# Will this change to a Trainium2 kernel pass its check?

The kernel runs 3 model parts in a row (olmo, olmoed, whisper) on the 8 cores of one Trainium2 chip. It is written with Tile and Bass and kept as a source tree under src/, which a build step joins into one file. The check builds it, runs it in the instruction-level simulator with the race detector on, and compares the outputs with a reference. The source before the change passes.

## The change

~~~diff
--- a/src/common/handover.py
+++ b/src/common/handover.py
@@ -11,7 +11,7 @@
     add = lambda m: k.nc.vector.tensor_tensor(out=x[rows, w * m : w * (m + 1)], in0=halves[rows, m], in1=halves[rows, die + m], op=ALU.add)
     return [add(m) for m in ms]
 def store_slots(k, out, slots, queue=None):
-    store(k, out.rearrange("(r t) (b c) -> (t b) r c", r=CORES, b=8), slots, queue)
+    return store(k, out.rearrange("(r t) (b c) -> (t b) r c", r=CORES, b=8), slots, queue)
 def store(k, out, rows, queue=None):
-    (queue or k.nc.scalar).dma_start(out=out, in_=rows)
+    return (queue or k.nc.scalar).dma_start(out=out, in_=rows)
 
--- a/src/olmo/ffn.py
+++ b/src/olmo/ffn.py
@@ -40,16 +40,16 @@
         p.wait(nc.gpsimd, "summed", 1)
 def down_sum(k, ps, i, n, ms):
     hidden = lambda m: k.hT[i][m // 2][:, m % 2]
-    weight = lambda m: k.wd[m // 2][:, m % 2, 512 * n : 512 * (n + 1)]
+    weight = lambda m: k.wd[m][:, 512 * n : 512 * (n + 1)]
     contract(k, ps[:], hidden, weight, ms, ms[0] == 0, ms[-1] == FT - 1)
 def down_copy(k, ps, i, n, copy):
     copy(k.part[i][n][:], ps[:])
     k.ex.send(k.part_all[i][:, 512 * n : 512 * (n + 1)], k.part[i][n][:], f"part{i}", rearrange="R (S t) f -> S (R t) f")
 def down_by_arrival(k, i, banks, copies):
     ps = [k.bank(b, [P, 512], F32, "dn") for b in banks]
-    for q in range(FT // 2):
+    for m in range(FT):
         for n in range(4):
-            down_sum(k, ps[n], i, n, range(2 * q, 2 * q + 2))
+            down_sum(k, ps[n], i, n, range(m, m + 1))
     for n in range(4):
         down_copy(k, ps[n], i, n, copies[n])
 def down_units(k, i, banks, copies):
--- a/src/olmo/loads.py
+++ b/src/olmo/loads.py
@@ -2,7 +2,7 @@
 from src.common.place import own
 from src.common.rope import angle_load
 from src.common.stream import Load, as_row
-from src.olmo.config import CW, D, E, F, KT, NT, TOK
+from src.olmo.config import CW, D, E, F, FT, KT, NT, TOK
 from src.olmo.plan import DEPTH
 def gain_load(k):
     k.tile("gain_row", [1, 3, CW], area="rows")
@@ -34,9 +34,9 @@
             k.gu_loads.append(Load((t, views[j][:, lo:hi, :, :])))
             for r in range(lo, hi):
                 k.wgu[j, r], k.wgu_tile[j, r] = t[:, r - lo, :, :], t
-    k.wd = [k.tile(f"wd{q}", [P, 2, D], area="down") for q in range(4)]
+    k.wd = [k.tile(f"wd{m}", [P, D], area="down") for m in range(FT)]
     src = k.ins["w_down"].rearrange("(k p) n -> p k n", p=P)
-    k.down_loads = [Load((t, t[:, j], src[:, 2 * q + j, :])) for q, t in enumerate(k.wd) for j in range(2)]
+    k.down_loads = [Load((t, src[:, m, :])) for m, t in enumerate(k.wd)]
 def load_own_rows(k):
     rows = k.ins["x"].rearrange("(i r) d -> r i d", i=NT)[own(k, TOK), :, :]
     k.stream.now(k.tile("xown", [P, NT, CW])[:], rows.rearrange("t i (b c) -> (t b) i c", b=8), k.nc.scalar)
--- a/src/olmo/stages.py
+++ b/src/olmo/stages.py
@@ -119,15 +119,15 @@
     y_norm(k, 1)
     y_part(k, 1)
     gate_up_open(k, 1)
-    gate_up(k, 1, range(0, 1))
+    gate_up(k, 1, range(0, 3))
     square_rows(k, fold_partials(k, 0, 1), 0)
     own_sums(k, 0, 0)
     own_rows(k, 0)
-    gate_up(k, 1, (1,))
+    gate_up(k, 1, (3,))
     norm_and_add(k, 0, 2, k.tile("rows0", [P, CW])[:])
     rows_to_all(k, k.rows0[:], next_x)
     sent = k.ex.let_go(k.rows0[0:1, 0:1])
-    gate_up(k, 1, range(2, 9))
+    gate_up(k, 1, range(4, 9))
     for t in range(9, 14):
         k.fill.add(gate_up, k, 1, (t,))
     k.fill.add(second_hidden, k)
--- a/src/olmoed/loads.py
+++ b/src/olmoed/loads.py
@@ -1,6 +1,7 @@
 from src.common.rope import angle_load
 from src.common.stream import Load, as_row, by_partition
-from src.olmoed.config import D, DC, DT, F, HL, KT, X, XC, XT
+from src.olmoed.config import D, DC, DT, HL, X, XC, XT
+from src.olmoed.plan import DOWN_AT, GATE_UP_AT
 def small_load(k):
     ins = k.ins
     k.maps("w", "wd")
@@ -21,22 +22,21 @@
         shape = list(src.shape)[1:]
         out.append(Load((k.tile(name, shape, area=area, at=None if at is None else at + step * n), src[n])))
     return out
-def gate_up_loads(k, c, names, experts=range(XC)):
+def gate_up_loads(k, c, name, experts=range(XC)):
     loads = []
-    for n in names:
-        for e in experts:
-            src = k.ins[n][e].rearrange("(b p j) f -> b p j f", b=4, j=4)[2 * c : 2 * c + 2]
-            tiles = [f"{n}{e}_{2 * c + h}" for h in range(2)]
-            loads += block_loads(k, tiles, src, f"gu{c}", 8 * e + 32 * (n == "w_up"), 4)
-            k.w |= {(n, e, 2 * c + h): getattr(k, t) for h, t in enumerate(tiles)}
+    for e in experts:
+        src = k.ins[name][e].rearrange("(b p j) f -> b p j f", b=4, j=4)[2 * c : 2 * c + 2]
+        tiles = [f"{name}{e}_{2 * c + h}" for h in range(2)]
+        loads += block_loads(k, tiles, src, *GATE_UP_AT[name, c][e], 4)
+        k.w |= {(name, e, 2 * c + h): getattr(k, t) for h, t in enumerate(tiles)}
     return loads
 def down_loads(k):
     loads = []
-    for x in range(XT):
+    for x, (area, at) in enumerate(DOWN_AT):
         src = by_partition(k.ins["w_down"][x])
         n = 4 if x < XT - 1 else 2
         for i in range(0, 4, n):
-            t = k.tile(f"wd{x}_{i}", [128, n, DT], area="gu0", at=4 * x + i)
+            t = k.tile(f"wd{x}_{i}", [128, n, DT], area=area, at=at + i)
             loads.append(Load((t, src[:, i : i + n])))
             for j in range(n):
                 k.wd[x, i + j] = t[:, j]
@@ -52,7 +52,9 @@
 def attention_loads(k):
     return [x for n in ("w_q", "w_k", "w_v") for x in head_loads(k, n)] + out_loads(k)
 def expert_loads(k):
-    return gate_up_loads(k, 0, ("w_gate",), (2, 3)) + gate_up_loads(k, 1, ("w_up",), (0, 1, 2))
+    return gate_up_loads(k, 0, "w_gate", (2, 3, 0, 1))
+def more_expert_loads(k):
+    return gate_up_loads(k, 0, "w_up") + gate_up_loads(k, 1, "w_up", (0, 1))
 def late_expert_loads(k):
-    return gate_up_loads(k, 0, ("w_gate",), (0, 1)) + gate_up_loads(k, 1, ("w_up",), (3,)) + gate_up_loads(k, 1, ("w_gate",))
+    return gate_up_loads(k, 1, "w_gate") + gate_up_loads(k, 1, "w_up", (2, 3))
 
--- a/src/olmoed/plan.py
+++ b/src/olmoed/plan.py
@@ -4,11 +4,12 @@
 from src.olmo.plan import flat
 from src.olmoed.config import DT, F, T, TEAM
 AREAS = {
-    "gu0": Span("low"),
+    "low": Span("low"),
+    "mid": Span("mid"),
     "attn": Span("high"),
-    "gu1": Span("mid", 0, 64, over=("attn",)),
+    "high": Span("high", over=("attn",)),
     "const": Span("const", 5.75, 2.25),
-    "early": Span("low", 0, 16, over=("gu0",)),
+    "early": Span("low", 0, 16, over=("low",)),
     "xT": Span("turn", 0, 4),
     "junk": Span("turn", 12, 4),
     "rows": Span("turn", 20, 4),
@@ -23,6 +24,13 @@
     "late": Span("rest", 26, 12.75, over=("out", "over_b")),
     "cols": Span("rest", 38.75, 1),
 }
+GATE_UP_AT = {
+    ("w_gate", 0): (("high", 0), ("high", 8), ("low", 16), ("low", 24)),
+    ("w_up", 0): (("low", 32), ("low", 40), ("low", 48), ("low", 56)),
+    ("w_gate", 1): (("mid", 0), ("mid", 8), ("mid", 16), ("mid", 24)),
+    ("w_up", 1): (("high", 16), ("high", 24), ("low", 0), ("low", 8)),
+}
+DOWN_AT = [("low", 16 + 4 * x) for x in range(12)] + [("high", 4 * x) for x in range(4)]
 TURN = (0, 1, 2, 3)
 TURN_LATER = (4, 0, 1, 2, 3)
 BANK = {"warm": 5, "sums0": 6, "sums1": 7}
--- a/src/olmoed/stages.py
+++ b/src/olmoed/stages.py
@@ -6,7 +6,7 @@
 from src.olmoed.config import DC, F, T
 from src.olmoed.constants import own_tokens, spread_expert_gain, spread_gates, spread_input_gain
 from src.olmoed.experts import exchange_hidden, gate_up_half, gather_tokens, hidden, token_rms
-from src.olmoed.loads import down_loads, expert_loads, gate_up_loads, late_expert_loads
+from src.olmoed.loads import down_loads, expert_loads, late_expert_loads, more_expert_loads
 from src.olmoed.plan import TURN_LATER
 from src.olmoed.outproj import send_partial_rows, send_residual_rows
 from src.olmoed.qkv import input_rms, project, transpose_x
@@ -33,24 +33,25 @@
     k.fill.emit(2)
     raw_scores(k)
     k.stream(expert_loads(k))
-    k.fill.emit(3)
+    k.fill.emit(4)
+    k.banks.take_turns(TURN_LATER)
     norm_factors(k)
     attend(k)
 def partial_rows(k):
-    sent = send_partial_rows(k)
-    k.fill.emit(1)
-    k.banks.take_turns(TURN_LATER)
-    k.stream(gate_up_loads(k, 0, ("w_up",)), behind=sent)
+    send_partial_rows(k)
+    k.stream(more_expert_loads(k))
     k.fill.emit(4)
     spread_gates(k)
     spread_expert_gain(k)
     assign_slots(k)
+    k.fill.emit(1)
     slots_on_partitions(k)
+    k.fill.emit(1)
     count_tokens(k)
+def finished_rows(k):
+    send_residual_rows(k)
     k.fill.drain()
     k.stream(late_expert_loads(k))
-def finished_rows(k):
-    send_residual_rows(k)
 def experts(k):
     keep_warm(k, 10, "warm")
     gather_tokens(k)
--- a/src/schedule.py
+++ b/src/schedule.py
@@ -1,5 +1,6 @@
 from src.common.handover import add_halves, store, store_slots, sums_to_all, sums_to_rank0
 from src.common.isa import P
+from src.common.order import follow
 from src.olmo import plan as olmo_plan
 from src.olmo import stages as olmo_stages
 from src.olmo.config import D
@@ -61,9 +62,13 @@
     with whisper.ex.phase(whisper_plan.PHASE, whisper_stages.receive_buffers(whisper)):
         whisper_stages.self_attention_half(whisper)
         whisper_stages.cross_attention_half(whisper)
-        store(olmo, olmo.out[0:P, :], olmoed.x[:], whisper.nc.sync)
-        store_slots(olmo, olmo.out[P:, :], olmo.out_all, whisper.nc.sync)
-        store(olmoed, olmoed.out[:, :], whisper.x[:], whisper.nc.sync)
-        whisper_stages.last_half(whisper)
+        whisper_stages.last_norm(whisper)
+        stores = [
+            store(olmo, olmo.out[0:P, :], olmoed.x[:], whisper.nc.sync),
+            store_slots(olmo, olmo.out[P:, :], olmo.out_all, whisper.nc.sync),
+            store(olmoed, olmoed.out[:, :], whisper.x[:], whisper.nc.sync),
+        ]
+        follow(whisper.tc, stores[0].ins, whisper.gates["ln_m"], "stores behind an exchange")
+        whisper_stages.last_product(whisper)
     store(whisper, whisper.out[:, :], whisper.recf[:].rearrange("t r c -> t (r c)"), whisper.nc.sync)
 
--- a/src/whisper/stages.py
+++ b/src/whisper/stages.py
@@ -51,6 +51,8 @@
     k.stream(down_loads(k), behind=k.gates["maxima"])
     cross_attention(k, diag)
     cross_output(k)
-def last_half(k):
-    mlp(k, ln_gathered(k, k.rec2, k.gb_m, k.c.ident[0:T, 0:T], "m"))
+def last_norm(k):
+    k.hT_m = ln_gathered(k, k.rec2, k.gb_m, k.c.ident[0:T, 0:T], "m")
+def last_product(k):
+    mlp(k, k.hT_m)
 
~~~

## Review

No result stands before this one. The change moves expert weight tiles in src/olmoed/plan.py and re-times streams. How does the olmoed plan place its areas, banks and turns before the change?

~~~text
$ cat -n src/olmoed/plan.py | sed -n '1,70p'
1	from src.common.arena import Span
2	from src.common.exchange import Phase
3	from src.common.isa import CORES
4	from src.olmo.plan import flat
5	from src.olmoed.config import DT, F, T, TEAM
6	AREAS = {
7	    "gu0": Span("low"),
8	    "attn": Span("high"),
9	    "gu1": Span("mid", 0, 64, over=("attn",)),
10	    "const": Span("const", 5.75, 2.25),
11	    "early": Span("low", 0, 16, over=("gu0",)),
12	    "xT": Span("turn", 0, 4),
13	    "junk": Span("turn", 12, 4),
14	    "rows": Span("turn", 20, 4),
15	    "hidden": Span("turn", 0, 12, over=("xT",)),
16	    "over_a": Span("turn", 12, over=("junk", "rows")),
17	    "over_c": Span("turn", 0, 12, over=("xT", "hidden")),
18	    "tail": Span("turn", 12, over=("junk", "rows", "over_a")),
19	    "x": Span("rest", 0, 4),
20	    "slots": Span("rest", 22.5, 3.5),
21	    "out": Span("rest", 26, 4),
22	    "over_b": Span("rest", 26, 12.75, over=("out",)),
23	    "late": Span("rest", 26, 12.75, over=("out", "over_b")),
24	    "cols": Span("rest", 38.75, 1),
25	}
26	TURN = (0, 1, 2, 3)
27	TURN_LATER = (4, 0, 1, 2, 3)
28	BANK = {"warm": 5, "sums0": 6, "sums1": 7}
29	def receive(k, before):
30	    k.st_every = before.ssq_all[0]
31	    k.parts, k.x2, k.x2_tile = flat(before.y_all1), flat(before.mix_all0), before.mix_all0
32	    k.hid_all = k.parts.rearrange("p (r f) -> p r f", r=TEAM)
33	OVERFLOW = Phase("over_c", {"over_every": ([128, CORES, F],)}, sets=("over",))
34	SUMS = Phase("hidden", {"halves": ([T, CORES, DT],)}, sets=("y", "y_rest"))
~~~

The plan shows the old areas: gu0 on low, attn on high, gu1 on mid of 64 over attn. How do Span and the arena resolve area bytes and the over tuple?

~~~text
$ cat -n src/common/arena.py | sed -n '1,80p'
1	from itertools import combinations, cycle
2	from typing import NamedTuple
3	from concourse import mybir
4	from src.common.isa import BF, F32, PSUM
5	KIB = 1024
6	ZONES = {"low": (0, 64), "mid": (64, 32), "high": (96, 32), "turn": (128, 32), "const": (160, 8), "rest": (168, 39.75)}
7	BANK_BYTES = 2048
8	class Span(NamedTuple):
9	    zone: str
10	    lo: float = 0
11	    size: float | None = None
12	    over: tuple = ()
13	    def range(self):
14	        start, whole = ZONES[self.zone]
15	        first = int((start + self.lo) * KIB)
16	        return first, first + int((whole - self.lo if self.size is None else self.size) * KIB)
17	def check_areas(layer, spans):
18	    for m, n in combinations(spans, 2):
19	        (a, b), (c, d) = spans[m].range(), spans[n].range()
20	        assert b <= c or d <= a or m in spans[n].over or n in spans[m].over, f"{layer}: areas {m} and {n} share bytes"
21	class Area:
22	    def __init__(self, pool, name, span):
23	        self.pool, self.name, self.places = pool, name, {}
24	        self.lo, self.hi = span.range()
25	        self.next = self.lo
26	    def tile(self, name, shape, dtype=BF, at=None):
27	        size = mybir.dt.size(dtype)
28	        for n in shape[1:]:
29	            size *= n
30	        size = -(-size // 32) * 32
31	        if at is not None:
32	            offset = self.lo + int(at * KIB)
33	        else:
34	            offset, room = self.places.setdefault(name, (self.next, size))
35	            assert size <= room, f"{name}: the first tile of this name was smaller"
36	            self.next = max(self.next, offset + room)
37	        assert self.lo <= offset and offset + size <= self.hi, f"{name}: area {self.name} is {offset + size - self.hi} bytes too small"
38	        return self.pool.tile(shape, dtype, name=name, tag=f"{name}_{offset}", offset=offset)
39	class Arena:
40	    def __init__(self, tc, stack):
41	        self.sbuf = stack.enter_context(tc.tile_pool(name="arena", bufs=1))
42	        self.psum = stack.enter_context(tc.tile_pool(name="banks", bufs=1, space=PSUM))
43	    def areas(self, layer, spans):
44	        check_areas(layer, spans)
45	        return {name: Area(self.sbuf, f"{layer}.{name}", span) for name, span in spans.items()}
46	    def bank(self, i, shape, dtype=F32, name="ps"):
47	        return self.psum.tile(shape, dtype, name=f"{name}_b{i}", tag=f"{name}_b{i}", offset=BANK_BYTES * i)
48	class Banks:
49	    def __init__(self, arena, names, turn):
50	        self.arena, self.names, self.turn = arena, names, cycle(turn)
51	    def tile(self, at, shape, dtype=F32, name="ps"):
52	        return self.arena.bank(self.names.get(at, at), shape, dtype, name)
53	    def next(self, shape, dtype=F32):
54	        return self.arena.bank(next(self.turn), shape, dtype)
55	    def take_turns(self, turn):
56	        self.turn = cycle(turn)
~~~

In which order do the stages of the olmoed part load, compute and exchange?

~~~text
$ cat -n src/olmoed/stages.py | sed -n '1,80p'
1	from src.common.isa import F32
2	from src.common.products import keep_warm
3	from src.olmoed.attention import (
4	    attend, norm_factors, raw_scores, rotation_tables, row_sum, send_row_sums, turn_heads, value_rows,
5	)
6	from src.olmoed.config import DC, F, T
7	from src.olmoed.constants import own_tokens, spread_expert_gain, spread_gates, spread_input_gain
8	from src.olmoed.experts import exchange_hidden, gate_up_half, gather_tokens, hidden, token_rms
9	from src.olmoed.loads import down_loads, expert_loads, gate_up_loads, late_expert_loads
10	from src.olmoed.plan import TURN_LATER
11	from src.olmoed.outproj import send_partial_rows, send_residual_rows
12	from src.olmoed.qkv import input_rms, project, transpose_x
13	from src.olmoed.routing import assign_slots, count_tokens, slot_scales, slots_on_partitions
14	WAIT_UP = 8
15	def prepare(k):
16	    own_tokens(k)
17	    spread_input_gain(k)
18	    rotation_tables(k)
19	    k.tile("st", [T, 2], F32, "early")
20	    k.maps("qk")
21	def attention(k):
22	    transpose_x(k)
23	    input_rms(k)
24	    k.ps_qk, k.ps_v = [k.turn([T, DC]) for _ in range(2)], k.turn([T, DC])
25	    for i, w in enumerate((k.w_q, k.w_k)):
26	        project(k, k.ps_qk[i][:], w)
27	        row_sum(k, i)
28	    send_row_sums(k)
29	    for i in range(2):
30	        turn_heads(k, i)
31	    project(k, k.ps_v[:], k.w_v)
32	    value_rows(k)
33	    k.fill.emit(2)
34	    raw_scores(k)
35	    k.stream(expert_loads(k))
36	    k.fill.emit(3)
37	    norm_factors(k)
38	    attend(k)
39	def partial_rows(k):
40	    sent = send_partial_rows(k)
41	    k.fill.emit(1)
42	    k.banks.take_turns(TURN_LATER)
43	    k.stream(gate_up_loads(k, 0, ("w_up",)), behind=sent)
44	    k.fill.emit(4)
45	    spread_gates(k)
46	    spread_expert_gain(k)
47	    assign_slots(k)
48	    slots_on_partitions(k)
49	    count_tokens(k)
50	    k.fill.drain()
51	    k.stream(late_expert_loads(k))
52	def finished_rows(k):
53	    send_residual_rows(k)
54	def experts(k):
55	    keep_warm(k, 10, "warm")
56	    gather_tokens(k)
57	    token_rms(k)
58	    k.ps_g, k.ps_u = k.turn([128, F]), k.turn([128, F])
59	    k.ps_last = [k.turn([128, F // 2]) for _ in range(2)]
60	    gate_up_half(k, 0)
61	    k.stream(down_loads(k))
62	    slot_scales(k)
63	    gate_up_half(k, 1, wait=WAIT_UP)
64	    hidden(k)
65	    exchange_hidden(k)
66	    keep_warm(k, 46, "warm")
~~~

In which order does the schedule interleave the stages of the three models?

~~~text
$ cat -n src/schedule.py | sed -n '1,75p'
1	from src.common.handover import add_halves, store, store_slots, sums_to_all, sums_to_rank0
2	from src.common.isa import P
3	from src.olmo import plan as olmo_plan
4	from src.olmo import stages as olmo_stages
5	from src.olmo.config import D
6	from src.olmoed import loads as olmoed_loads
7	from src.olmoed import plan as olmoed_plan
8	from src.olmoed import stages as olmoed_stages
9	from src.olmoed.constants import constants as olmoed_constants
10	from src.olmoed.down import down
11	from src.olmoed.overflow import overflow
12	from src.whisper import loads as whisper_loads
13	from src.whisper import plan as whisper_plan
14	from src.whisper import stages as whisper_stages
15	from src.whisper.config import T as TEXT
16	def run(olmo, olmoed, whisper):
17	    olmoed.tile("x", [P, D], area="x")
18	    run_olmo(olmo, olmoed)
19	    run_olmoed(olmo, olmoed, whisper)
20	    run_whisper(olmo, olmoed, whisper)
21	def run_olmo(olmo, olmoed):
22	    with olmo.ex.phase(olmo_plan.PHASE, [*olmo_plan.PHASE.tiles(olmo), olmoed.x]):
23	        olmo_stages.start(olmo)
24	        olmo_stages.queries_and_keys(olmo)
25	        olmo_stages.attention(olmo)
26	        olmo_stages.output_projection(olmo)
27	        olmoed_constants(olmoed)
28	        olmoed.stream([olmoed_loads.small_load(olmoed)])
29	        olmo_stages.hidden(olmo)
30	        loads = olmoed_loads.attention_loads(olmoed)
31	        sent = olmo_stages.first_sums(olmo)
32	        olmoed.stream(loads[:3], behind=sent)
33	        sent = olmo_stages.first_rows(olmo, olmoed.x)
34	        olmoed.stream(loads[3:], behind=sent)
35	        olmoed.fill = olmo.fill
36	        olmoed_plan.receive(olmoed, olmo)
37	        olmoed_stages.prepare(olmoed)
38	        olmoed_stages.attention(olmoed)
39	        olmoed_stages.partial_rows(olmoed)
40	        olmoed.stream(olmoed_loads.late_expert_loads(olmoed))
41	        olmoed_stages.finished_rows(olmoed)
42	        olmo_stages.last_rows(olmo)
43	        olmoed_stages.experts(olmoed)
44	def run_olmoed(olmo, olmoed, whisper):
45	    overflow(olmoed)
46	    shared = olmoed_plan.SUMS.tiles(olmoed)
47	    olmoed.nc.gpsimd.memset(olmoed.halves[TEXT:, 1:], 0.0)
48	    with olmoed.ex.phase(olmoed_plan.SUMS, shared):
49	        whisper_stages.prepare(whisper)
50	        whisper.stream(whisper_loads.first_loads(whisper))
51	        down(olmoed)
52	        sums_to_all(olmoed, olmoed.y, olmoed.halves, TEXT)
53	        whisper_stages.start(whisper)
54	        whisper.tile("x", [P, D], area="x")
55	        *_, first = add_halves(olmoed, olmoed.halves, whisper.x, range(3), slice(0, TEXT))
56	        whisper.stream(whisper_loads.input_loads(whisper), behind=first)
57	        sums_to_rank0(olmoed, olmoed.y, olmoed.halves, TEXT)
58	    add_halves(olmoed, olmoed.halves, whisper.x, (3,), slice(0, TEXT))
59	    add_halves(olmoed, olmoed.halves, whisper.x, range(4), slice(TEXT, P))
60	def run_whisper(olmo, olmoed, whisper):
61	    with whisper.ex.phase(whisper_plan.PHASE, whisper_stages.receive_buffers(whisper)):
62	        whisper_stages.self_attention_half(whisper)
63	        whisper_stages.cross_attention_half(whisper)
64	        store(olmo, olmo.out[0:P, :], olmoed.x[:], whisper.nc.sync)
65	        store_slots(olmo, olmo.out[P:, :], olmo.out_all, whisper.nc.sync)
66	        store(olmoed, olmoed.out[:, :], whisper.x[:], whisper.nc.sync)
67	        whisper_stages.last_half(whisper)
68	    store(whisper, whisper.out[:, :], whisper.recf[:].rearrange("t r c -> t (r c)"), whisper.nc.sync)
~~~

The area offsets of olmo decide which olmo tiles lie under the expert loads. What spans does the olmo plan hold?

~~~text
$ cat -n src/olmo/plan.py | sed -n '1,50p'
1	from src.common.arena import Span
2	from src.common.exchange import Phase
3	from src.common.isa import BF, CORES, F32, P
4	from src.olmo.config import CW, H, YW
5	AREAS = {
6	    "gate_up": Span("low"),
7	    "attn": Span("mid", 0, 12),
8	    "down": Span("mid", over=("attn",)),
9	    "x": Span("high", 0, 8),
10	    "xT": Span("high", 8, 8),
11	    "rope": Span("high", 16, 14),
12	    "rows": Span("high", 30, 2),
13	    "over": Span("turn"),
14	    "const": Span("const", 4.5, 1.25),
15	    "recv": Span("rest", 4, 18.5),
16	    "small": Span("rest", 30),
17	}
18	GU_BANKS = ((0, 1, 2, 3), (4, 5, 6, 7))
19	PHASE = Phase(
20	    "recv",
21	    {
22	        "y_all0": ([P, CORES, YW], F32),
23	        "y_all1": ([P, CORES, YW], F32),
24	        "y_own0": ([P, YW], F32),
25	        "y_own1": ([P, YW], F32),
26	        "ssq_all0": ([2 * CORES, P], F32),
27	        "ssq_all1": ([2 * CORES, P], F32),
28	        "mix_all1": ([P, CORES, H, P],),
29	        "mix_all0": ([P, CORES, H, P],),
30	    },
31	    sets=("ssq0", "ssq1", "mix0", "mix1"),
32	    reuse={
33	        "y0": "ssq0", "sums": "ssq0", "rows1": "ssq0", "y1": "ssq1", "part1": "ssq1",
34	        "part0": "mix0", "parts": "mix0", "hidden": "mix0", "x": "mix1", "x2": "mix1",
35	    },
36	)
37	def flat(t):
38	    t = t[:].rearrange("p r c -> p (r c)").bitcast(BF) if len(t.shape) == 3 else t[:].rearrange("p r h t -> p (r h t)")
39	    return t[:, 0 : CORES * CW]
40	def receive_again(k):
41	    k.part_all = [flat(k.mix_all0), flat(k.y_all0)]
42	    k.out_all = k.mix_all1[:].rearrange("p r h t -> p r (h t)")
43	DEPTH = 4
~~~

Tiles are made through tile_pool with explicit offsets. What do the docs say about reads of tiles whose bytes were given to a later tile?

~~~text
$ grep -rnE '[Oo]verlap|releas|deadlock|same bytes|stale' docs
(library or docs, not printed)
~~~

Line 167 of docs/SKILL.md names a documented case for pool.tile with an offset. Where do the docs explain what a placed tile does to tiles on the same bytes?

~~~text
$ grep -rnE 'pool\.tile\(.*offset|placed|offset=N' docs
(library or docs, not printed)
~~~

Docs lines point to docs/trainium-docs/programming-models/02-tile.md lines 48 to 56. What happens to a later read of the earlier tile?

~~~text
$ cat -n docs/trainium-docs/programming-models/02-tile.md | sed -n '40,85p'
(library or docs, not printed)
~~~

The docs page says that a placed tile's first write waits for the last use of tiles written earlier on its bytes. Which whisper areas and phase tiles lie where the moved stores read?

~~~text
$ grep -rnE . src/whisper/plan.py
1:from src.common.arena import Span
2:from src.common.exchange import Phase
3:from src.common.isa import F32
4:from src.whisper.config import COLS, GH, HALF, PAD, T
5:AREAS = {
6:    "early": Span("mid", 0, 64),
7:    "later": Span("low"),
8:    "act": Span("turn", 12),
9:    "act_m": Span("turn", 0, 8),
10:    "x": Span("turn", 8, 4),
11:    "const": Span("rest", 4, 4),
12:    "act_c": Span("rest", 8, 14),
13:    "recv": Span("rest", 22),
14:}
15:EARLY = ("w_k", "w_v", "w_q", "w_ck", "w_cq", "w_o")
16:BANK = {"k0": 0, "k1": 1, "k2": 2, "t0": 3, "S0": 4, "S0a": 4, "S0b": 5, "S1": 6, "S1a": 6, "S1b": 7}
17:PHASE = Phase(
18:    "recv",
19:    {
20:        **{name: ([128, n * (8 * HALF + PAD)],) for name, n in (("recs_f", 3), ("recmA", 1), ("recmB", 2))},
21:        "rec1": ([T, 8, 86], F32),
22:        "mrec": ([T, GH], F32),
23:        "orec": ([128, GH, HALF],),
24:        "rec2": ([T, 8, 86], F32),
25:        "recd0": ([T, 8, COLS // 2],),
26:        "recd1": ([T, 8, COLS // 2],),
27:        "recf": ([T, 8, COLS],),
28:    },
29:    sets=("mix", "x1", "maxima", "outputs", "mixA", "mixB", "x2", "down0", "down1", "rows"),
30:)
31:PLAN = {
32:    "warm0": 26, "warm_a": 3, "qkvw": 4, "e3w": 14, "e4w": 17, "e5w": 2, "ln_m": 4,
33:    "e1": 14, "e2": 18, "ln_c": 3, "cq": 2, "per_pair": 2,
34:    "rescale_at": 5,
35:    "piece": 1280,
36:    "kv_order": "T00 T01 T10 T11 T20 T21 K00 T30 K01 T31 K02 K03 T40 K04 T41 K05 K06 T50 K07 T51 K08 K09 "
37:                "K10 K11 K12 K13 K14 K15 K16 K17 K18 K19 H0 H2 H4 H6 H8 "
38:                "V00 V01 V10 V11 V20 V21 V30 V31 V40 V41 V50 V51",
39:    "v_evac": "AAADDD",
40:}
~~~

DOWN_AT puts four weights in high, which whisper early spans. Does the kernel's build set a manual schedule?

~~~text
$ grep -rnE 'manual_schedule|TileContext|high_priority|tile_critical|gates\[|gates =|add_manual_dep|def let_go|def arrive' src
src/olmoed/routing.py:7:    nc.vector.tensor_scalar(out=mask[:], in0=k.gates[:], scalar1=0.0, scalar2=None, op0=ALU.not_equal)
src/olmoed/routing.py:36:    nc.vector.tensor_copy(out=cols[:, 0:XC], in_=k.gates[:, XT:])
src/olmoed/overflow.py:50:        out=gate[:], in0=k.slot[:, XT:], scalar=float(CAP), in1=k.gates[:, XT:], op0=ALU.is_ge, op1=ALU.mult
src/olmoed/constants.py:35:    for out, at in ((k.gates[:, 0:XT], of_team(k, XT, TEAM)), (k.gates[:, XT:], own(k, XC))):
src/main.py:23:        with tc.manual_schedule():
src/whisper/cross_attn.py:42:    k.gates["maxima"] = nc.vector.tensor_copy(k.mb[:], mloc[:])
src/whisper/stages.py:42:    k.stream(query_loads(k), behind=k.gates["mix"])
src/whisper/stages.py:48:    k.stream(value_loads(k), behind=k.gates["ln_c"])
src/whisper/stages.py:51:    k.stream(down_loads(k), behind=k.gates["maxima"])
src/whisper/self_attn.py:70:    k.gates["mix"] = nc.vector.tensor_tensor(k.mix[:].rearrange("p t b -> p b t"), O[:], rl[:], ALU.mult)
src/whisper/layernorm.py:57:    k.gates["ln_" + tag] = v.bn_aggr(mv[:], rec[:, :, 80:86])
src/common/stream.py:25:        with self.tc.tile_critical(name=name, done=done) as section:
src/common/order.py:6:        self.section = k.tc.tile_critical(name=name, done=self.done)
src/common/order.py:41:    tc.add_manual_dep(later, earlier.ins.name, sync, reason=why)
src/common/exchange.py:43:    def arrive(self, name):
src/common/exchange.py:49:    def let_go(self, *places):
~~~

src/main.py line 23 sets tc.manual_schedule; ln_m is the bn_aggr on DVE at layernorm.py line 57. The stores now wait for ln_m. Does ln_gathered write a tile on bytes that the stores still read?

~~~text
$ cat -n src/whisper/layernorm.py | sed -n '1,80p'
1	from src.common.isa import AF, ALU, BF, F32
2	from src.common.norms import inv_rms
3	from src.common.products import keep_warm, transposes
4	from src.whisper.config import COLS, D, EPS, KT, PAD, T
5	from src.whisper.plan import PLAN
6	EVAC = (("D", (0, 1, 2)), ("A", (3, 4)), ("D", (5, 6, 7)), ("A", (8, 9)))
7	READY = (0, 3, 1, 4, 2, 5, 8, 6, 9, 7)
8	def rstd_of(k, mv, tag):
9	    rstd = k.tile("rstd_" + tag, [T, 1], F32, "const")
10	    inv_rms(k, rstd[:], mv[:, 1:2], EPS)
11	    return rstd
12	def transpose_h(k, h, gb, perm, tag):
13	    nc, (gain, bias) = k.nc, gb
14	    flat = k.tile("hT_" + tag, [128, KT * T + PAD], area="act_m" if tag == "m" else "act")
15	    nc.gpsimd.memset(flat[:, KT * T:], 0.0)
16	    hT = flat[:, 0:KT * T].rearrange("p (k t) -> p k t", k=KT)
17	    views = []
18	    for (_, ks), at in zip(EVAC, ("S0a", "S1a", "S0b", "S1b")):
19	        ps = k.bank(at, [128, len(ks), T], BF, f"tr_{tag}{at}")
20	        views.append(ps)
21	        transposes(k, ps, [h[:, i::KT] for i in ks], perm)
22	    if tag == "c":
23	        k.fill.emit(PLAN["ln_c"])
24	    if tag == "m":
25	        keep_warm(k, PLAN["ln_m"], "t0")
26	    for (eng, ks), ps in zip(EVAC, views):
27	        for n, i in enumerate(ks):
28	            if eng == "D":
29	                nc.vector.tensor_scalar(hT[:, i, :], ps[:, n, :], gain[:, i:i + 1], bias[:, i:i + 1], ALU.mult, ALU.add)
30	            else:
31	                nc.scalar.activation(hT[:, i, :], ps[:, n, :], AF.Identity, bias=bias[:, i:i + 1], scale=gain[:, i:i + 1])
32	    return flat, hT
33	def ln_input(k):
34	    v, x = k.nc.vector, k.x[0:T, 0:D]
35	    st, mv = k.tile("st_a", [T, 4, 6], F32, "const"), k.tile("mv_a", [T, 2], F32, "const")
36	    for i in range(4):
37	        v.bn_stats(st[:, i, :], x[:, 320 * i:320 * (i + 1)])
38	    v.bn_aggr(mv[:], st[:])
39	    rstd = rstd_of(k, mv, "a")
40	    h = k.tile("h_a", [T, D], area="act")
41	    v.tensor_scalar(h[:], x, mv[:, 0:1], rstd[:], ALU.subtract, ALU.mult)
42	    return transpose_h(k, h, k.gb_a, k.perm[:], "a")
43	def residual_payload(k, ps, tag):
44	    pay = k.tile("pay_" + tag, [T, 86], F32, "act_m")
45	    pb = pay[:].bitcast(BF)[:, 0:COLS]
46	    k.nc.vector.tensor_copy(pb, ps)
47	    k.nc.vector.bn_stats(pay[:, 80:86], pb)
48	    return pay
49	def split_residual(k, x, tag):
50	    xb, rest = k.tile("xb_" + tag, [T, COLS], area="act_m"), k.tile("xr_" + tag, [T, COLS], F32, "act_m")
51	    k.nc.gpsimd.tensor_copy(xb[:], x[:])
52	    k.nc.gpsimd.tensor_tensor(rest[:], x[:], xb[:], ALU.subtract)
53	    return xb, rest
54	def ln_gathered(k, rec, gb, perm, tag):
55	    v = k.nc.vector
56	    mv = k.tile("mv_" + tag, [T, 2], F32, "const")
57	    k.gates["ln_" + tag] = v.bn_aggr(mv[:], rec[:, :, 80:86])
58	    rstd = rstd_of(k, mv, tag)
59	    x = rec[:].bitcast(BF)[:, :, 0:COLS]
60	    h = k.tile("h_" + tag, [T, D], area="act_m" if tag == "m" else "act")
61	    v.tensor_scalar(h[:].rearrange("t (r c) -> t r c", r=8), x, mv[:, 0:1], rstd[:], ALU.subtract, ALU.mult)
62	    return transpose_h(k, h, gb, perm, tag)
~~~

Which areas do the whisper activations have?

~~~text
$ grep -rnE 'ROWS|"(act|act_m|act_c|x|const)"' src/whisper
src/whisper/cross_attn.py:27:    mloc = k.tile("mloc", [T, GH], F32, "act")
src/whisper/cross_attn.py:41:    k.tile("mb", [T, GH], area="const")
src/whisper/cross_attn.py:46:    theirs, top, a = k.tile("mb_r", [T, GH], area="const"), k.tile("top", [T, GH], F32, "const"), k.tile("a", [T, GH], F32, "const")
src/whisper/cross_attn.py:54:    A = k.tile("A", [128, GH, T], F32, "act_c")
src/whisper/cross_attn.py:59:    pT = k.tile("pT_c", [128, NKT, GH * T], area="act_c")
src/whisper/cross_attn.py:88:    oth, own = k.tile("oth", [128, GH, HALF], area="act"), k.tile("own", [128, GH, HALF], F32, "act")
src/whisper/cross_attn.py:92:    osum, rl = k.tile("osum", [128, GH, HALF], F32, "act"), k.tile("rl_c", [64, GH, HALF], F32, "act")
src/whisper/cross_attn.py:121:    nc.vector.tensor_tensor(k.tile("x2", [T, COLS], F32, "act_m")[:], yps[0:T, 0:COLS], k.x1r[:], ALU.add)
src/whisper/stages.py:26:    k.side = Side(k, "const")
src/whisper/masks.py:7:    g.tensor_copy(k.tile("maskq", [HALF, T], area="const")[:, 0:HALF], k.c.causal[0:HALF, 0:HALF])
src/whisper/masks.py:8:    triangle(g, k.tile("maskk", [T, HALF], area="const")[:], 0.0, NEG, lower=False)
src/whisper/masks.py:9:    g.memset(k.tile("low", [T, 1], F32, "const")[:], 0.0)
src/whisper/masks.py:11:    g.tensor_scalar(k.tile("nident", [T, T], area="const")[:], k.c.ident[0:T, 0:T], -1.0, None, ALU.mult)
src/whisper/masks.py:14:    g.memset(k.tile("QBs", [128, 3, 2, HALF], area="act")[:], 0.0)
src/whisper/masks.py:15:    k.tile("mix", [128, HALF, 3], area="act")
src/whisper/masks.py:16:    k.tile("mixA", [128, HALF], area="act")
src/whisper/masks.py:17:    g.memset(k.tile("mixB", [128, HALF, 2], area="act")[64:128, :, 1:2], 0.0)
src/whisper/masks.py:18:    g.memset(k.tile("QBf", [128, 6 * T + PAD], area="act")[:], 0.0)
src/whisper/masks.py:24:    k.side.clear_on_second(k.maskk[:], k.low[:], k.tile("keep", [T, 1], F32, "const")[:])
src/whisper/masks.py:26:    swap, ident = k.tile("swap", [T, T], area="const"), k.c.ident
src/whisper/masks.py:29:    k.side.choose(k.tile("perm", [T, T], area="const")[:], ident[0:T, 0:T], swap[:])
src/whisper/masks.py:31:    k.nc.scalar.copy(k.tile("x_own", [T, COLS], area="act")[:], k.x[0:T, own(k, COLS)])
src/whisper/mlp.py:21:    hid = k.tile("hid", [128, 5 * T + PAD], area="act_c")
src/whisper/mlp.py:34:        part = k.tile(f"part{h}", [T, 8, COLS // 2], area="act_c")
src/whisper/plan.py:8:    "act": Span("turn", 12),
src/whisper/plan.py:9:    "act_m": Span("turn", 0, 8),
src/whisper/plan.py:10:    "x": Span("turn", 8, 4),
src/whisper/plan.py:11:    "const": Span("rest", 4, 4),
src/whisper/plan.py:12:    "act_c": Span("rest", 8, 14),
src/whisper/vectors.py:5:ROWS = {"b_k": 320, "b_q": 320, "b_v": 320, "b_o": COLS, "b_co": COLS, "b_down": COLS, "b_cq": 320}
src/whisper/vectors.py:8:    k.row = {n: k.tile("row_" + n, [1, w], area="early") for n, w in ROWS.items()}
src/whisper/vectors.py:32:    gb = k.tile("gbf_" + t, [128, 2 * len(t), KT], F32, "const")
src/whisper/vectors.py:38:    k.nc.vector.tensor_copy(k.tile("vb", [128, 8], F32, "const")[:], ps[:, 0:8])
src/whisper/vectors.py:39:    k.nc.vector.tensor_copy(k.tile("bcv", [128, 12], area="const")[:], ps[:, 8:20])
src/whisper/self_attn.py:18:    kT = k.tile("kT", [128, 3, T], area="act")
src/whisper/self_attn.py:19:    v = k.tile("v", [T, GH + 1, 64], area="act")
src/whisper/self_attn.py:32:    d = k.tile(name, [n, GH, n], area="act")
src/whisper/self_attn.py:46:    nm = k.tile("nm_s", [HALF, GH], F32, "const")
src/whisper/self_attn.py:57:    pT = k.tile("pT_s", [T, GH, HALF], area="act")
src/whisper/self_attn.py:64:    rl = k.tile("rl_s", [128, 3, HALF], F32, "act")
(49 lines in all)
~~~

The printed lines give ln_gathered const and act_m tiles, away from the store sources; GH is not shown. A and pT_c are act_c tiles written before the stores in source order, over the olmo receive area from rest 4. Does the check find a cycle through the new follow?

## Verdict

1. Expert weights move, and the three final stores move behind last_norm, the first one tied to gates ln_m.
2. DOWN_AT covers low 16 to 64 and high 0 to 16, whose c=0 weights are read by gate_up_half(0) before down_loads. Second-half weights lie in mid, high 16 to 32 and low 0 to 16, outside these spans.
3. Whisper early covers mid and high. first_loads precedes down. Whether its first tiles reach high was not computed, so this stays open.
4. Stores: out_all is mix_all1 in olmo recv, rest 4 to 22.5. Whisper act_c is rest 8 to 22 and holds A and pT_c, written in cross_attention_half before the stores in source order. The Tile page makes the first write wait for the last use. If pT_c shares bytes with mix_all1, its write waits for that store. Before, the store had no follow. Now the manual schedule keeps the store behind stores[0] on sync, which waits for ln_m, which needs the cross-attention output and so pT_c. That is a cycle. The exact offsets were not read (YW and GH are unseen), so the overlap is likely, not proven. It weighs most.

Forecast: deadlock.

## The check

~~~text
tile_stack_olmo_olmoed_whisper.py: 49 modules, 2295 lines
E   concourse.bass_interp.DeadlockException: Deadlock detected!
E   Tile A_4426 (needed by I-4427, InstTensorCopy from src/whisper/cross_attn.py:55) is waiting for a slot of tag 'A_185984' of pool 'arena' (bufs=1); live tiles on the bytes of that tag's free slots: mix_all1_117.
E   Tile y2_ps_b3_4604 (needed by I-4605, InstMatmult from src/common/products.py:25) is waiting for a slot of tag 'y2_ps_b3' (without tag= or offset=, a tile's tag is its name) of pool 'banks' (bufs=1); live tiles on the bytes of that tag's free slots: a_ps_b3_4424.
E   If tiles on the same bytes must be live at the same time, give one of them other bytes, for example with offset= or a larger ring window.
Core 0 deadlocked waiting for tile slot A_4426 (space=SB, bytes=245760, tag=Some("A_185984_arena_95")) in I-4427
Core 0 deadlocked waiting for tile slot y2_ps_b3_4604 (space=PSUM, bytes=262144, tag=Some("y2_ps_b3_banks_98")) in I-4605
(cores stuck: [0]; every core's waits and its program are in check.log)
1 failed
~~~

## Finding the cause

The check names A at cross_attn.py line 55 waiting for mix_all1_117, which store_slots reads through out_all. Which lines of the changed source use out_all or mix_all1, so that store_slots is known to be the last reader?

~~~text
$ grep -rnE 'out_all|mix_all1|store_slots|area="over_b"|last_half' src
src/olmoed/overflow.py:39:    hT = k.tile("over_hT", [128, KT, T], area="over_b")
src/olmoed/overflow.py:46:    sum_squares(k, rstd[:], k.x2, k.tile("over_junk", [T, D], area="over_b")[:])
src/olmoed/overflow.py:62:    act, hid = k.tile("over_act", [T, F], F32, "over_b"), k.tile("over_hid", [T, F], area="over_b")
src/olmoed/overflow.py:67:    hidT = k.tile("over_hidT", [128, 4, T], area="over_b")
src/schedule.py:1:from src.common.handover import add_halves, store, store_slots, sums_to_all, sums_to_rank0
src/schedule.py:68:            store_slots(olmo, olmo.out[P:, :], olmo.out_all, whisper.nc.sync),
src/common/handover.py:13:def store_slots(k, out, slots, queue=None):
src/olmo/stages.py:19:    k.mix_all, k.ssq_all = (k.mix_all0, k.mix_all1), (k.ssq_all0, k.ssq_all1)
src/olmo/stages.py:145:    norm_and_add(k, 1, 5, k.out_all[:, 0, :])
src/olmo/stages.py:146:    k.ex.to_rank0(k.out_all, "rows1")
src/olmo/plan.py:28:        "mix_all1": ([P, CORES, H, P],),
src/olmo/plan.py:42:    k.out_all = k.mix_all1[:].rearrange("p r h t -> p r (h t)")
~~~

The check also lists y2_ps_b3 waiting for a_ps_b3, which follows from the blocked A. Which lines of check.log name what waits?

~~~text
$ grep -rnE 'mix_all1|stores behind|waiting for|I-4427|handover.py' check.log
2:Core 0, ins I-4441, InstTensorTensor from src/whisper/cross_attn.py:89 deadlocked waiting for instruction I-4427, InstTensorCopy from src/whisper/cross_attn.py:55 to complete in instruction I-4441
3:Core 0, ins I-4442, BassTileSwitchBlock from src/common/exchange.py:55 deadlocked waiting for instruction I-4441, InstTensorTensor from src/whisper/cross_attn.py:89 to complete in instruction I-4442
4:Core 0, ins I-4571, InstRemoteWaitInc from src/common/exchange.py:35 deadlocked waiting for instruction I-4509, InstRemoteDMAHostgenTriggerAnt from src/common/exchange.py:72 to start in instruction I-4571
5:Core 0, ins I-4571, InstRemoteWaitInc from src/common/exchange.py:35 deadlocked waiting for instruction I-4484, InstRemoteDMAHostgenTriggerAnt from src/common/exchange.py:72 to start in instruction I-4571
6:Core 0, ins I-4571, InstRemoteWaitInc from src/common/exchange.py:35 deadlocked waiting for instruction I-4547, InstRemoteDMAHostgenTriggerAnt from src/common/exchange.py:72 to start in instruction I-4571
7:Core 0, ins I-4571, InstRemoteWaitInc from src/common/exchange.py:35 deadlocked waiting for instruction I-4459, InstRemoteDMAHostgenTriggerAnt from src/common/exchange.py:72 to start in instruction I-4571
8:Core 0, ins I-4571, InstRemoteWaitInc from src/common/exchange.py:35 deadlocked waiting for instruction I-4522, InstRemoteDMAHostgenTriggerAnt from src/common/exchange.py:72 to start in instruction I-4571
9:Core 0, ins I-4571, InstRemoteWaitInc from src/common/exchange.py:35 deadlocked waiting for instruction I-4497, InstRemoteDMAHostgenTriggerAnt from src/common/exchange.py:72 to start in instruction I-4571
10:Core 0, ins I-4571, InstRemoteWaitInc from src/common/exchange.py:35 deadlocked waiting for instruction I-4560, InstRemoteDMAHostgenTriggerAnt from src/common/exchange.py:72 to start in instruction I-4571
11:Core 0, ins I-4571, InstRemoteWaitInc from src/common/exchange.py:35 deadlocked waiting for instruction I-4472, InstRemoteDMAHostgenTriggerAnt from src/common/exchange.py:72 to start in instruction I-4571
12:Core 0, ins I-4571, InstRemoteWaitInc from src/common/exchange.py:35 deadlocked waiting for instruction I-4535, InstRemoteDMAHostgenTriggerAnt from src/common/exchange.py:72 to start in instruction I-4571
13:Core 0, ins I-4571, InstRemoteWaitInc from src/common/exchange.py:35 deadlocked waiting for instruction I-4447, InstRemoteDMAHostgenTriggerAnt from src/common/exchange.py:72 to start in instruction I-4571
14:Core 0, ins I-4571, InstRemoteWaitInc from src/common/exchange.py:35 deadlocked waiting for instruction I-4510, InstRemoteDMAHostgenTriggerAnt from src/common/exchange.py:72 to start in instruction I-4571
15:Core 0, ins I-4571, InstRemoteWaitInc from src/common/exchange.py:35 deadlocked waiting for instruction I-4485, InstRemoteDMAHostgenTriggerAnt from src/common/exchange.py:72 to start in instruction I-4571
[cut]
~~~

The check names a tensor copy at cross_attn.py line 55 as the first blocked instruction. Which act_c tiles stand around it, and what leads from A to the x2 exchange?

~~~text
$ cat -n src/whisper/cross_attn.py | sed -n '50,124p'
50	    exponents(k, a[:], top[:])
51	    d = diagonals(k, k.c.ident[0:T, 0:T], a, "diag_a")
52	    ps = k.bank("t0", name="a_ps")
53	    k.nc.tensor.matmul(ps[:, 0:480], k.c.ones[0:T, :], d[:].rearrange("q h t -> q (h t)"), start=True, stop=True)
54	    A = k.tile("A", [128, GH, T], F32, "act_c")
55	    k.nc.scalar.copy(A[:], ps[:, 0:480].rearrange("p (h t) -> p h t", h=GH))
56	    return A
57	def weigh_frames(k, diag):
58	    nc, QB, KTp = k.nc, k.QB, k.kv.KTp
59	    pT = k.tile("pT_c", [128, NKT, GH * T], area="act_c")
60	    ol = k.bank("k2", name="ol_ps")
61	    dg = diag[:].rearrange("q h t -> q (h t)")
62	    def scores(t):
63	        st = k.bank(("S0a", "S0b", "S1a", "S1b")[t % 4], name="st_ps")
64	        nc.tensor.matmul(st[:, 0:480], k.c.ones[0:T, :], dg, start=True, stop=False)
65	        for p in range(3):
66	            cols, q = slice(2 * T * p, min(2 * T * (p + 1), 5 * T)), QB[:, p, p // 2:, :].rearrange("d s t -> d (s t)")
67	            nc.tensor.matmul(st[:, cols], KTp[:, p, 128 * t:128 * t + 128], q, start=False, stop=(p == 2))
68	        exponents(k, pT[:, t, :], st[:, 0:480])
69	    def weighted(t):
70	        k.kv.need_values(t)
71	        for h in range(GH):
72	            nc.tensor.matmul(ol[:, T * h:T * h + T], k.Vaug[:, t, h, :], pT[:, t, T * h:T * h + T],
73	                             start=(t == 0 and h == 0), stop=(t == NKT - 1 and h == GH - 1), skip_group_check=True)
74	    for t in range(NKT):
75	        scores(t)
76	        k.fill.emit(1)
77	        if t >= 2:
78	            weighted(t - 2)
79	        if t == PLAN["rescale_at"]:
80	            A = rescale(k)
81	    weighted(NKT - 2)
82	    weighted(NKT - 1)
83	    return ol[:, 0:480].rearrange("p (h t) -> p h t", h=GH), A
84	def cross_attention(k, diag):
85	    v = k.nc.vector
86	    o5, A = weigh_frames(k, diag)
87	    k.fill.drain()
88	    oth, own = k.tile("oth", [128, GH, HALF], area="act"), k.tile("own", [128, GH, HALF], F32, "act")
89	    v.tensor_tensor(oth[:], o5[:, :, HALF:T], A[:, :, HALF:T], ALU.mult)
90	    k.ex.to_pair([(k.orec[:], oth[:])], "outputs", [k.orec[:]])
91	    v.tensor_tensor(own[:], o5[:, :, 0:HALF], A[:, :, 0:HALF], ALU.mult)
92	    osum, rl = k.tile("osum", [128, GH, HALF], F32, "act"), k.tile("rl_c", [64, GH, HALF], F32, "act")
93	    parts = (slice(0, 2), slice(2, GH))
94	    for hs in parts:
95	        v.tensor_tensor(osum[:, hs, :], own[:, hs, :], k.orec[:, hs, :], ALU.add)
96	    for hs in parts:
97	        for _ in inverse_ln(k, rl[:, hs, :], osum[64:128, hs, :]):
98	            pass
99	    for h in range(2):
100	        v.tensor_tensor(k.mixA[64 * h:64 * h + 64, :], osum[0:64, h, :], rl[:, h, :], ALU.mult)
101	    k.ex.swap(k.recmA[:, 0:8 * HALF].rearrange("p (r t) -> p r t", r=8), k.mixA[:], "mixA", repeat=GATHER)
102	    mixB = k.mixB[:].rearrange("p t b -> p b t")
103	    v.tensor_tensor(mixB[0:64, :, :], osum[0:64, 2::2, :], rl[:, 2::2, :], ALU.mult)
104	    v.tensor_tensor(mixB[64:128, 0, :], osum[0:64, 3, :], rl[:, 3, :], ALU.mult)
105	    k.ex.swap(k.recmB[:, 0:16 * HALF].rearrange("p (r c) -> p r c", r=8), k.mixB[:].rearrange("p t b -> p (t b)"), "mixB", repeat=GATHER)
106	def cross_output(k):
107	    nc = k.nc
108	    keep_warm(k, PLAN["e3w"], "S1")
109	    yps = k.bank("t0", name="y2_ps")
110	    y, at = yps[:, 0:COLS], [(g, b) for g in range(4) for b in range(3)]
111	    open_with_bias(k, y, "b_co")
112	    bias = lambda i: k.bcv[:, 4 * at[i][1] + at[i][0]:4 * at[i][1] + at[i][0] + 1].to_broadcast([128, 128])
113	    contract(k, y, bias, lambda i: k.w_co[:, *at[i], :], range(len(at)), first=False, last=False)
114	    nc.tensor.matmul(y, k.c.ident[0:T, :], k.x1b[:], start=False, stop=False)
115	    contract(k, y, lambda g: k.recmA[:, T * g:T * g + 128], lambda g: k.w_co[:, g, 0, :], range(4), first=False, last=False)
116	    rest = [(g, b) for g in range(4) for b in range(2)]
117	    mixB = lambda i: k.recmB[:, 2 * T * rest[i][0] + rest[i][1]:2 * T * rest[i][0] + rest[i][1] + 255:2]
118	    contract(k, y, mixB, lambda i: k.w_co[:, rest[i][0], 1 + rest[i][1], :], range(len(rest)), first=False)
119	    pay = residual_payload(k, yps[0:T, 0:COLS], "2")
120	    k.ex.swap(k.rec2[:], pay[:], "x2", repeat=GATHER)
121	    nc.vector.tensor_tensor(k.tile("x2", [T, COLS], F32, "act_m")[:], yps[0:T, 0:COLS], k.x1r[:], ALU.add)
122	    keep_warm(k, PLAN["e4w"], "k0")
~~~

The source shows out_all as a view of mix_all1, with the final read in src/schedule.py line 68; check.log shows cross_attn.py line 89 blocked behind line 55 and exchange waits behind it. Does issuing store_slots ahead of last_norm, outside the gated pair, end the cycle?

The message names tile A at src/whisper/cross_attn.py line 55 waiting for mix_all1. out_all is a view of mix_all1 (src/olmo/plan.py line 42), and store_slots reads it at src/schedule.py line 68, so A's first write waits for that store. The manual schedule keeps the sync queue in written order, hence store_slots stands behind stores[0], which the new follow line holds until gates ln_m. That bn_aggr in ln_gathered needs the x2 exchange, whose payload comes from cross_output, which needs the products with A in cross_attention. The chain closes on itself. The change set it off with the follow on stores[0] ahead of store_slots; before, the stores had no follow of their own.

~~~diff
--- a/src/schedule.py
+++ b/src/schedule.py
@@ -62,10 +62,10 @@
     with whisper.ex.phase(whisper_plan.PHASE, whisper_stages.receive_buffers(whisper)):
         whisper_stages.self_attention_half(whisper)
         whisper_stages.cross_attention_half(whisper)
+        store_slots(olmo, olmo.out[P:, :], olmo.out_all, whisper.nc.sync)
         whisper_stages.last_norm(whisper)
         stores = [
             store(olmo, olmo.out[0:P, :], olmoed.x[:], whisper.nc.sync),
-            store_slots(olmo, olmo.out[P:, :], olmo.out_all, whisper.nc.sync),
             store(olmoed, olmoed.out[:, :], whisper.x[:], whisper.nc.sync),
         ]
         follow(whisper.tc, stores[0].ins, whisper.gates["ln_m"], "stores behind an exchange")
~~~

The slot store then issues on sync before the gated store, so mix_all1 is free for A and the scheduler likely finds an order. The other two stores stay behind ln_m. The build likely succeeds and the run likely passes.

~~~text
tile_stack_olmo_olmoed_whisper.py: 49 modules, 2295 lines
Relative error of output 0 in the simulator: 4.606e-03
Relative error of output 1 in the simulator: 5.827e-03
Relative error of output 2 in the simulator: 6.940e-03
1 passed
~~~

The fix was run again with one part left out at a time (lines of the changed kernel):
- src/schedule.py:65: needed; without it: E   AssertionError: relative error 7.074770e-01 > 2e-2 in output 0
- src/schedule.py:68: needed; without it: E   concourse.bass_interp.DeadlockException: Deadlock detected!

## Why

In src/schedule.py the change makes stores[0] follow whisper.gates["ln_m"] and writes store_slots after it on sync. By 02-tile.md, a tc.manual_schedule() region without engines= makes every engine issue in written order, so store_slots stood behind that gate. It reads mix_all1 through olmo.out_all. Tile's scheduler stopped at the build with A (src/whisper/cross_attn.py line 54) waiting for a slot on bytes where mix_all1 was live. The ln_m bn_aggr reads rec2, which the x2 exchange fills from products that need A: a cycle. With store_slots written before last_norm the check passed; with the gated copy left in as well, the deadlock returned. In these runs, the read of mix_all1 queued behind a store gated on a result of A failed, while the same read with no such gate ahead held, though written after A.

Read before the verdict: src/olmoed/plan.py:1-70, src/common/arena.py:1-80, src/olmoed/stages.py:1-80, src/schedule.py:1-75, src/olmo/plan.py:1-50, docs/trainium-docs/programming-models/02-tile.md:40-85, src/whisper/layernorm.py:1-80.
